# Will this change to a Trainium2 kernel pass its check?

The kernel runs 3 model parts in a row (vith, minicpm2, bitnet) on the 8 cores of one Trainium2 chip. It is written with Tile and Bass and kept as a source tree under src/, which a build step joins into one file. The check builds it, runs it in the instruction-level simulator with the race detector on, and compares the outputs with a reference. The source before the change passes.

## The change

~~~diff
--- a/src/bitnet/attention.py
+++ b/src/bitnet/attention.py
@@ -31,7 +31,7 @@
     for at, heads, b in pairs():
         nc.tensor.matmul(cols[:, heads, b], lhsT=kT[:, at, :], rhs=q[:, heads, b], start=True, stop=True)
     new = k.scratch((P, c.HEADS, SEQ), F32, "row32", 3)
-    nc.gpsimd.tensor_mul(by_group(new[:]), by_group(q), grouped(k.buf("b_turned")[:, c.HEADS :, :]))
+    nc.vector.tensor_mul(by_group(new[:]), by_group(q), grouped(k.buf("b_turned")[:, c.HEADS :, :]))
     flat = k.scratch((PAST, c.HEADS, SEQ), F32, "row32", 3)
     nc.vector.tensor_copy(flat[:], cols)
     rows = k.bank("sc", (HALF, 2, PAST + 1))
--- a/src/bitnet/plan.py
+++ b/src/bitnet/plan.py
@@ -22,8 +22,8 @@
     a.buf("b_wqkv", (P, c.TILES, Q_OWN + 2 * KV_OWN), BF16, "m_qkvA", "b_qkv")
     a.buf("b_wo", (P, c.TILES, Q_OWN), BF16, "m_ffnA2", "b_out")
     a.buf("b_wg", (P, c.TILES, FF_OWN), BF16, "m_ffnA2", "b_ffn")
-    a.buf("b_wu", (P, c.TILES, FF_OWN), BF16, "m_ffnB2", "b_ffn", over="m_wgu")
-    a.buf("b_wd", (c.FF_P, CORES, c.FF_TILES, Q_OWN), BF16, "m_ffnB", "end")
+    a.buf("b_wu", (P, c.TILES, FF_OWN), BF16, "m_ffnB2", "b_ffn", over="v_hidden")
+    a.buf("b_wd", (c.FF_P, CORES, c.FF_TILES, Q_OWN), BF16, "m_ffnB2", "end")
     a.buf("b_rope", (P, P), BF16, "start", "b_attn")
     a.buf("b_gm", (c.T, Q_OWN), BF16, "start", "b_out")
     a.buf("b_rms", (P, c.T), F32, "b_out", "b_ffn")
--- a/src/common/arena.py
+++ b/src/common/arena.py
@@ -42,7 +42,7 @@
         b = self.buffers[name] = Buffer(name, tuple(shape), dtype, self.at[first], self.at[last], over)
         if over:
             base = self.buffers[over]
-            assert base.last < b.first and b.bytes <= base.bytes, name
+            assert max(base.last, base.held) < b.first and b.bytes <= base.bytes, name
             base.held = b.last
     def solve(self):
         rng, best = random.Random(1), None
--- a/src/common/matmul.py
+++ b/src/common/matmul.py
@@ -3,8 +3,8 @@
     for i, (lhsT, rhs) in enumerate(pairs):
         inst = nc.tensor.matmul(out, lhsT=lhsT, rhs=rhs, start=i == 0, stop=i == last)
     return inst
-def keep_warm(k, n, ring="sc"):
-    out = k.bank(ring, (128, 512))
+def keep_warm(k, n):
+    out = k.bank("sc", (128, 512))
     for _ in range(n):
         k.nc.tensor.matmul(out, lhsT=k.buf("ident")[:], rhs=k.buf("warm")[:], start=True, stop=True)
 def fold(nc, out, ident, parts):
--- a/src/common/softmax.py
+++ b/src/common/softmax.py
@@ -1,6 +1,5 @@
 from dataclasses import dataclass
 from src.common.dims import ACT, ALU, AX, BF16, F32, P
-from src.common.matmul import keep_warm
 @dataclass
 class Item:
     t: int
@@ -38,7 +37,6 @@
             exponentials(k, it, rows[it.t].total(it.h))
         if it := at(i - 1):
             turn(k, it)
-        keep_warm(k, 1, "mm")
         if it := at(i - 2):
             rows[it.t].mix(it, values)
             if it.h == heads - 1:
--- a/src/minicpm2/plan.py
+++ b/src/minicpm2/plan.py
@@ -22,8 +22,8 @@
     a.buf("m_wqkv", (P, c.TILES, Q + 2 * K), BF16, "v_attn", "m_qkvB")
     for half in range(2):
         a.buf(f"m_wo{half}", (P, c.TILES // 2, c.D), BF16, "v_attn", "m_ffnA")
-    a.buf("m_wgu", (P, 2, c.TILES, c.FF_TILES * c.FF_P), BF16, "v_ffnA", "m_ffnB")
-    a.buf("m_wdown", (c.FF_P, c.FF_TILES, c.D), BF16, "v_ffnB", "m_ffnB2")
+    a.buf("m_wgu", (P, 2, c.TILES, c.FF_TILES * c.FF_P), BF16, "m_qkvA", "m_ffnB", over="v_hidden")
+    a.buf("m_wdown", (c.FF_P, c.FF_TILES, c.D), BF16, "v_ffnA", "m_ffnB2")
     a.buf("m_qA", (P, c.T), BF16, "m_qkvA", "m_qkvB")
     a.buf("m_qB", (c.HD, c.T), BF16, "m_qkvA", "m_qkvB")
     a.buf("m_kk", (P, c.T), BF16, "m_qkvA", "m_qkvB")
--- a/src/schedule.py
+++ b/src/schedule.py
@@ -7,7 +7,7 @@
 from src.bitnet import qkv as b_qkv
 from src.bitnet import rope as b_rope
 from src.common import consts, vectors
-from src.common.exchange import Wire, box
+from src.common.exchange import Wire
 from src.common.groups import A, B
 from src.common.matmul import keep_warm
 from src.common.order import gpsimd_behind
@@ -55,6 +55,7 @@
     b_rope.load(k)
     b_out_proj.load_gain(k)
     stream.issue(v_plan.LOADS)
+    v_plan.load_hidden(k, stream)
     consts.make(k)
     v_norm_in.load_own_rows(k, pid)
     stats = [v_norm_in.statistics(k, t) for t in A.range]
@@ -83,24 +84,23 @@
     warm = lambda times, n: (call(keep_warm, k, n) for _ in range(times))
     v_ffn.fold_bias(k)
     run(v_out_proj.project(k, A))
-    run(weave(v_out_proj.normalize(k, A), *spread(chain(*warm(3, 4)), 1, times=3)))
+    run(weave(v_out_proj.normalize(k, A), *spread(chain(*warm(3, 2)), 1, times=3)))
     run(v_out_proj.project(k, B))
-    run(weave(v_out_proj.normalize(k, B), *spread(chain(*warm(3, 4)), 1, times=3)))
+    run(weave(v_out_proj.normalize(k, B), *spread(chain(*warm(3, 2)), 1, times=3)))
     keep_warm(k, 6)
 def vith_to_minicpm2(k, stream):
     keys = b_cache.turn_keys(k)
-    m_plan.load_hidden(k, stream)
+    stream.issue(m_plan.DOWN_LOADS)
     run(weave(v_ffn.run(k, A), *spread(keys, 3, times=7)))
-    stream.issue(m_plan.DOWN_LOADS)
     first = chain(call(v_handover.finish, k, A), m_norm_in.run(k, A))
     run(weave(v_ffn.run(k, B), *spread(keys, 1, times=8), (6, first, 0)))
-    keep_warm(k, 8)
     stream.trickle(6)
+    m_plan.load_hidden(k, stream)
     stream.issue(b_plan.LOADS[:3])
+    keep_warm(k, 4)
     run(m_qkv.heads(k, A), call(v_handover.finish, k, B), m_norm_in.run(k, B))
     run(weave(m_attention.run(k, A), (3, v_handover.rows(k, A), 0)))
 def minicpm2_to_bitnet(k, stream):
-    keep_warm(k, 6)
     b_cache.load_values(k, stream)
     run(m_qkv.heads(k, B))
     run(m_out_proj.project(k, A))
@@ -108,11 +108,10 @@
     second, loads = m_out_proj.normalize(k, B), call(stream.issue, b_plan.LOADS[3:5])
     store = chain(call(gpsimd_behind, k, k.buf("m_x1B")[:, 0, :]), call(v_handover.store, k))
     run(weave(m_ffn.run(k, A), (3, chain(m_out_proj.project(k, B), loads, store), 0), *spread(second, 4)))
-    b_plan.load_down(k, stream)
     first = chain(call(m_handover.finish, k, A), b_norm_in.run(k))
-    ffn = [(6, first, 0), (8, m_handover.turn_rows(k, A), 0), (9, call(stream.issue, b_plan.LOADS[5:]), 0)]
-    ffn += [(9, call(b_norm_in.send_rows, k), 0)]
-    run(weave(m_ffn.run(k, B), *ffn))
+    loads = chain(call(stream.issue, b_plan.LOADS[5:]), call(b_plan.load_down, k, stream))
+    ffn = [(6, first, 0), (8, m_handover.turn_rows(k, A), 0), (9, loads, 0)]
+    run(weave(m_ffn.run(k, B), *ffn, (9, call(b_norm_in.send_rows, k), 0)))
 def bitnet(k):
     b_norm_in.in_order(k)
     b_qkv.run(k)
@@ -121,20 +120,19 @@
     m_handover.store(k, A)
     b_attention.run(k)
     b_attention.send(k)
-    keep_warm(k, 8)
-    m_handover.finish(k, B)
-    run(m_handover.turn_rows(k, B))
+    keep_warm(k, 4)
     b_out_proj.project(k)
     b_out_proj.send(k)
-    keep_warm(k, 16)
+    m_handover.finish(k, B)
+    keep_warm(k, 3)
     b_out_proj.turn(k)
     b_out_proj.inverse_rms(k)
-    m_handover.send_rows(k, B)
     b_ffn.up(k)
     b_ffn.send(k)
-    keep_warm(k, 22)
-    gpsimd_behind(k, box(k, "B1", 1))
+    run(m_handover.turn_rows(k, B))
+    m_handover.send_rows(k, B)
+    keep_warm(k, 8)
+    b_ffn.down(k)
     m_handover.store(k, B)
-    b_ffn.down(k)
     b_ffn.output(k, k.outs[2])
 
--- a/src/vith/ffn.py
+++ b/src/vith/ffn.py
@@ -3,9 +3,10 @@
 from src.common.exchange import box, scatter_tiles
 from src.common.groups import by_owner
 from src.common.matmul import accumulate
+from src.vith import plan
 from src.vith.config import C as c
 def fold_bias(k):
-    nc, w, n = k.nc, k.buf("v_wup"), c.FF_TILES
+    nc, w, n = k.nc, plan.w_up(k), c.FF_TILES
     b = k.scratch((P, c.TILES), BF16, "v_bm", 1)
     nc.vector.tensor_copy(b[:], vectors.cols(k, "vith_b_m"))
     acc = k.bank("st", (P, n))
@@ -14,15 +15,16 @@
     nc.vector.tensor_add(k.buf("v_bup")[:], acc, vectors.cols(k, "vith_b_up"))
 def up(k, g):
     nc, h, hid = k.nc, box(k, f"{g.name}0", CORES, c.TILES, g.mine), k.buf(f"v_hid{g.name}")
+    w_up = plan.w_up(k)
     for f in range(c.FF_TILES):
         acc = k.bank("mm", (P, g.tokens))
         cols = slice(f * P, (f + 1) * P)
-        accumulate(nc, acc, [(k.buf("v_wup")[:, i, cols], by_owner(h, i)) for i in range(c.TILES)])
+        accumulate(nc, acc, [(w_up[:, i, cols], by_owner(h, i)) for i in range(c.TILES)])
         nc.scalar.activation(hid[:, f, :], acc, ACT.Gelu_apprx_tanh, bias=k.buf("v_bup")[:, f : f + 1])
         yield
 def run(k, g):
     part = k.buf("v_part")
     yield from up(k, g)
-    yield from down.partial(k, c, k.buf(f"v_hid{g.name}"), k.buf("v_wdown"), part)
+    yield from down.partial(k, c, k.buf(f"v_hid{g.name}"), plan.w_down(k), part)
     scatter_tiles(k, box(k, f"{g.name}1", CORES, c.TILES, g.mine), part[:])
 
--- a/src/vith/plan.py
+++ b/src/vith/plan.py
@@ -22,8 +22,6 @@
 ]
 LOADS = [
     Load("v_wo", "vith_w_o", "(p k) n -> p k n"),
-    Load("v_wup", "vith_w_up"),
-    Load("v_wdown", "vith_w_down"),
 ]
 def plan(a):
     a.buf("v_x", (P, CHUNKS, c.D), BF16, "start", "v_qkv")
@@ -37,8 +35,7 @@
     for w in ("v_wq", "v_wk", "v_wv"):
         a.buf(w, (P, c.TILES, c.COLS), BF16, "start", "v_qkv")
     a.buf("v_wo", (P, c.TILES, c.D), BF16, "start", "v_out")
-    a.buf("v_wup", (P, c.TILES, c.FF_TILES * P), BF16, "start", "v_ffnB")
-    a.buf("v_wdown", (P, c.FF_TILES, c.D), BF16, "start", "v_ffnB")
+    a.buf("v_hidden", (P, 2, c.FF_TILES * c.D), BF16, "start", "v_ffnB")
     a.buf("v_qT", (c.HD, c.HEADS, c.T), BF16, "v_qkv", "v_attn")
     a.buf("v_kT", (c.HD, c.HEADS, c.T), BF16, "v_qkv", "v_attn")
     a.buf("v_v", (P, CHUNKS, c.COLS), BF16, "v_qkv", "v_attn")
@@ -53,4 +50,11 @@
         a.buf(f"v_h2{g.name}", (P, c.TILES, n), BF16, "v_out", ffn)
         a.buf(f"v_hid{g.name}", (P, c.FF_TILES, g.tokens), BF16, ffn, ffn)
         a.buf(f"v_rows{g.name}", (n, c.D), BF16, after, "m_qkvB")
+def w_up(k):
+    return k.buf("v_hidden")[:, 0, :].rearrange("p (k n) -> p k n", k=c.TILES)
+def w_down(k):
+    return k.buf("v_hidden")[:, 1, :].rearrange("p (k n) -> p k n", k=c.FF_TILES)
+def load_hidden(k, stream):
+    pairs = ((w_up(k), "vith_w_up"), (w_down(k), "vith_w_down"))
+    stream.fill(k.buf("v_hidden"), [(w, k.ins[n].rearrange("(k p) n -> p k n", p=P)) for w, n in pairs])
 
~~~

## Review

The diff moves loads, keep_warm calls, and the store, send_rows and finish steps of minicpm2's handover in src/schedule.py, and drops gpsimd_behind on box B1. In what order do these steps stand before the change in src/schedule.py, from the loads to the end?

~~~text
$ cat -n src/schedule.py | sed -n '28,107p'
28	from src.vith import norm_in as v_norm_in
29	from src.vith import out_proj as v_out_proj
30	from src.vith import plan as v_plan
31	from src.vith import qkv as v_qkv
32	from src.vith.config import C as V
33	PHASES = [
34	    "start", "v_qkv", "v_attn", "v_out", "v_ffnA", "v_ffnB",
35	    "m_qkvA", "m_qkvB", "m_ffnA", "m_ffnA2", "m_ffnB", "m_ffnB2", "b_qkv", "b_attn", "b_out", "b_ffn", "end",
36	]
37	DRAM = {"y0": (V.T, V.D), "y1": (M.T, M.D)}
38	SENDS = 25
39	def program(k, stack):
40	    stream = Stream(k)
41	    vith_start(k, stream)
42	    k.wire = Wire(k, stack, SENDS, DRAM)
43	    vith_middle(k, stream)
44	    vith_to_minicpm2(k, stream)
45	    minicpm2_to_bitnet(k, stream)
46	    bitnet(k)
47	def vith_start(k, stream):
48	    pid = k.nc.gpsimd.partition_id()
49	    v_norm_in.load(k)
50	    v_norm_in.load_gains(k)
51	    stream.issue(v_plan.QKV_LOADS)
52	    v_norm_in.load_bias(k)
53	    vectors.load(k)
54	    m_rope.load(k)
55	    b_rope.load(k)
56	    b_out_proj.load_gain(k)
57	    stream.issue(v_plan.LOADS)
58	    consts.make(k)
59	    v_norm_in.load_own_rows(k, pid)
60	    stats = [v_norm_in.statistics(k, t) for t in A.range]
61	    for t, (low, r) in zip(A.range, stats):
62	        v_norm_in.apply(k, t, low, r)
63	    stats = [v_norm_in.statistics(k, t) for t in B.range[:1]]
64	    keep_warm(k, 12)
65	    v_norm_in.prepare(k)
66	    v_norm_in.turn(k, A)
67	    stats += [v_norm_in.statistics(k, t) for t in B.range[1:]]
68	    for t, (low, r) in zip(B.range, stats):
69	        v_norm_in.apply(k, t, low, r)
70	    vectors.turn(k)
71	    v_qkv.prepare(k)
72	    run(v_qkv.run(k, A))
73	    v_norm_in.turn(k, B)
74	    small = chain(*(call(v_norm_in.turn_own_rows, k, g) for g in (A, B)), m_rope.make(k), call(b_rope.make, k))
75	    run(weave(v_qkv.run(k, B), *spread(small, 2)))
76	def vith_middle(k, stream):
77	    b_cache.load_keys(k, stream)
78	    stream.issue(m_plan.LOADS)
79	    stream.trickle(3)
80	    for half in range(2):
81	        m_plan.load_out(k, stream, half)
82	    run(v_attention.run(k))
83	    warm = lambda times, n: (call(keep_warm, k, n) for _ in range(times))
84	    v_ffn.fold_bias(k)
85	    run(v_out_proj.project(k, A))
86	    run(weave(v_out_proj.normalize(k, A), *spread(chain(*warm(3, 4)), 1, times=3)))
87	    run(v_out_proj.project(k, B))
88	    run(weave(v_out_proj.normalize(k, B), *spread(chain(*warm(3, 4)), 1, times=3)))
89	    keep_warm(k, 6)
90	def vith_to_minicpm2(k, stream):
91	    keys = b_cache.turn_keys(k)
92	    m_plan.load_hidden(k, stream)
93	    run(weave(v_ffn.run(k, A), *spread(keys, 3, times=7)))
94	    stream.issue(m_plan.DOWN_LOADS)
95	    first = chain(call(v_handover.finish, k, A), m_norm_in.run(k, A))
96	    run(weave(v_ffn.run(k, B), *spread(keys, 1, times=8), (6, first, 0)))
97	    keep_warm(k, 8)
98	    stream.trickle(6)
99	    stream.issue(b_plan.LOADS[:3])
100	    run(m_qkv.heads(k, A), call(v_handover.finish, k, B), m_norm_in.run(k, B))
101	    run(weave(m_attention.run(k, A), (3, v_handover.rows(k, A), 0)))
102	def minicpm2_to_bitnet(k, stream):
103	    keep_warm(k, 6)
104	    b_cache.load_values(k, stream)
105	    run(m_qkv.heads(k, B))
106	    run(m_out_proj.project(k, A))
107	    run(weave(m_attention.run(k, B), *spread(m_out_proj.normalize(k, A), 1), (6, v_handover.rows(k, B), 0)))
~~~

Lines 90-107 showed load_hidden before v_ffn.run for A, and v_handover.finish(B) after DOWN_LOADS; lines after 107 were not shown, though the diff prints bitnet's part. The imported Wire and box point to src/common/exchange.py. Which semaphores do sends and receives use, and what does gpsimd or box order?

~~~text
$ cat -n src/common/exchange.py | sed -n '1,80p'
1	from dataclasses import dataclass
2	from src.common.dims import BF16, F32, P, WORLD
3	BOXES = {
4	    "A0": (P, 3072),
5	    "A1": (P, 3840),
6	    "B0": (P, 3072),
7	    "B1": (P, 3072),
8	    "X": (P, 320),
9	}
10	SUMS = "sums"
11	def plan(arena, first, last):
12	    for name, (p, cols) in BOXES.items():
13	        arena.buf(f"box_{name}", (p, cols), BF16, first, last)
14	    arena.buf(f"box_{SUMS}", (P, 8), F32, first, last)
15	@dataclass
16	class Move:
17	    out: object
18	    src: object
19	    how: dict
20	def gather(out, src, pattern):
21	    return Move(out, src, dict(repeat=pattern))
22	def scatter(out, src, pattern):
23	    return Move(out, src, dict(rearrange=pattern))
24	class Wire:
25	    def __init__(self, k, stack, sends, dram):
26	        self.dram = {name: k.nc.dram_tensor(name, list(shape), BF16) for name, shape in dram.items()}
27	        boxes = [k.buf(f"box_{name}")[:] for name in (*BOXES, SUMS)]
28	        whole = [t[tuple(slice(None) for _ in t.shape)] for t in self.dram.values()]
29	        self.cc = stack.enter_context(k.tc.collective(replica_groups=WORLD, shared_outs=[*boxes, *whole], sems=sends))
30	        self.sems = list(self.cc.sems)
31	    def take(self):
32	        return self.sems.pop(0)
33	    def send(self, *moves):
34	        sem, total = self.take(), 0
35	        for m in moves:
36	            total += self.cc.remote_dma_broadcast_einops(m.out, m.src, remote_sem=sem, **m.how)
37	        self.cc.wait_inc(sem, total, acquire=[m.out for m in moves])
38	def box(k, name, *dims):
39	    n, letters = 1, "abcd"[: len(dims)]
40	    for d in dims:
41	        n *= d
42	    v = k.buf(f"box_{name}")[:, :n]
43	    if len(dims) == 1:
44	        return v
45	    sizes = dict(zip(letters[:-1], dims))
46	    return v.rearrange(f"p ({' '.join(letters)}) -> p {' '.join(letters)}", **sizes)
47	def gather_tiles(k, out, src):
48	    flat = src.rearrange("p m t -> p (m t)")
49	    k.wire.send(gather(out.rearrange("p r m t -> p r (m t)"), flat, "R p f -> S p R f"))
50	def scatter_tiles(k, out, src):
51	    flat = lambda t: t.rearrange("p r m t -> p r (m t)")
52	    k.wire.send(scatter(flat(out), flat(src), "R p S f -> S p R f"))
53	def scatter_mix(k, out, src):
54	    k.wire.send(scatter(out, src, "R (S j) t n -> S (t j) R n"))
~~~

The schedule lines named the stream object and its issue and trickle; the diff moves fills and makes load_hidden use v_hidden. Where in src are Stream, gpsimd_behind, load_hidden, load_down, v_wup, v_wdown, m_wgu and handover's finish, store and send_rows set or used?

~~~text
$ grep -rnE 'class Stream|gpsimd_behind|load_hidden|load_down|v_wup|v_wdown|m_wgu|b_wu|b_wd|m_wdown|def (finish|store|send_rows|turn_rows|rows|fill|issue|trickle)|keep_warm' src
src/minicpm2/handover.py:6:def finish(k, g):
src/minicpm2/handover.py:9:def turn_rows(k, g):
src/minicpm2/handover.py:11:def send_rows(k, g):
src/minicpm2/handover.py:13:def store(k, g):
src/minicpm2/plan.py:15:DOWN_LOADS = [Load("m_wdown", "minicpm2_w_down", p=c.FF_P)]
src/minicpm2/plan.py:25:    a.buf("m_wgu", (P, 2, c.TILES, c.FF_TILES * c.FF_P), BF16, "v_ffnA", "m_ffnB")
src/minicpm2/plan.py:26:    a.buf("m_wdown", (c.FF_P, c.FF_TILES, c.D), BF16, "v_ffnB", "m_ffnB2")
src/minicpm2/plan.py:47:def load_hidden(k, stream):
src/minicpm2/plan.py:48:    tile = k.buf("m_wgu")
src/minicpm2/ffn.py:13:            w = k.buf("m_wgu")[:, i]
src/minicpm2/ffn.py:24:    yield from down.partial(k, c, k.buf(f"m_hid{g.name}"), k.buf("m_wdown"), part)
src/schedule.py:12:from src.common.matmul import keep_warm
src/schedule.py:13:from src.common.order import gpsimd_behind
src/schedule.py:64:    keep_warm(k, 12)
src/schedule.py:83:    warm = lambda times, n: (call(keep_warm, k, n) for _ in range(times))
src/schedule.py:89:    keep_warm(k, 6)
src/schedule.py:92:    m_plan.load_hidden(k, stream)
src/schedule.py:97:    keep_warm(k, 8)
src/schedule.py:103:    keep_warm(k, 6)
src/schedule.py:109:    store = chain(call(gpsimd_behind, k, k.buf("m_x1B")[:, 0, :]), call(v_handover.store, k))
src/schedule.py:111:    b_plan.load_down(k, stream)
src/schedule.py:124:    keep_warm(k, 8)
src/schedule.py:129:    keep_warm(k, 16)
src/schedule.py:135:    keep_warm(k, 22)
src/schedule.py:136:    gpsimd_behind(k, box(k, "B1", 1))
src/common/output.py:3:def send_rows(k, rows, g, name):
src/common/output.py:8:def store_rows(k, out, g, name):
src/common/stream.py:13:class Stream:
src/common/stream.py:18:    def trickle(self, depth):
src/common/stream.py:20:    def fill(self, tile, copies):
src/common/stream.py:32:    def issue(self, loads):
src/common/order.py:1:def gpsimd_behind(k, value):
src/common/root.py:23:def store(k, out, buffer):
src/common/matmul.py:6:def keep_warm(k, n, ring="sc"):
src/common/softmax.py:3:from src.common.matmul import keep_warm
src/common/softmax.py:41:        keep_warm(k, 1, "mm")
src/vith/handover.py:7:def finish(k, g):
src/vith/handover.py:13:def rows(k, g):
src/vith/handover.py:17:def store(k):
src/vith/norm_in.py:5:from src.common.matmul import keep_warm
(56 lines in all)
~~~

Lines 33-37 of exchange.py showed Wire.send taking a fresh semaphore per send and acquiring the local box, but nothing that waits for remote readers. Which file names each box, and which step writes or reads it, so that a moved finish may read a box a later send overwrites?

~~~text
$ grep -rnE 'box\(|wire\.|scatter_tiles|gather_tiles|scatter_mix|gather\(|scatter\(' src
src/minicpm2/handover.py:7:    acc = down.folded(k, box(k, f"{g.name}1", CORES, c.TILES, g.mine))
src/minicpm2/norm_in.py:3:from src.common.exchange import box, gather_tiles
src/minicpm2/norm_in.py:8:    gather_tiles(k, box(k, f"{g.name}0", CORES, c.TILES, g.mine), h)
src/minicpm2/attention.py:3:from src.common.exchange import box, scatter_mix
src/minicpm2/attention.py:20:            out = box(k, f"{g.name}1", CORES, c.COLS)[: g.mine]
src/minicpm2/attention.py:21:            scatter_mix(k, out, mix[:])
src/minicpm2/ffn.py:3:from src.common.exchange import box, scatter_tiles
src/minicpm2/ffn.py:8:    nc, h, hid = k.nc, box(k, f"{g.name}0", CORES, c.TILES, g.mine), k.buf(f"m_hid{g.name}")
src/minicpm2/ffn.py:25:    scatter_tiles(k, box(k, f"{g.name}1", CORES, c.TILES, g.mine), part[:])
src/minicpm2/out_proj.py:3:from src.common.exchange import box, gather_tiles
src/minicpm2/out_proj.py:6:    mix = box(k, f"{g.name}1", c.D)[: g.mine]
src/minicpm2/out_proj.py:11:    gather_tiles(k, box(k, f"{g.name}0", CORES, c.TILES, g.mine), h2)
src/minicpm2/qkv.py:9:    nc, w, hg, kk = k.nc, k.buf("m_wqkv"), box(k, f"{g.name}0", CORES, c.TILES, g.mine), k.buf("m_kk")
src/minicpm2/qkv.py:22:    nc, w, hg = k.nc, k.buf("m_wqkv"), box(k, f"{g.name}0", CORES, c.TILES, g.mine)
src/schedule.py:136:    gpsimd_behind(k, box(k, "B1", 1))
src/common/output.py:4:    every = k.wire.dram[name]
src/common/output.py:9:    root.store(k, out[g.cols, :], k.wire.dram[name][g.cols, :])
src/common/root.py:10:    sem, cc = k.wire.take(), k.wire.cc
src/common/exchange.py:20:def gather(out, src, pattern):
src/common/exchange.py:22:def scatter(out, src, pattern):
src/common/exchange.py:38:def box(k, name, *dims):
src/common/exchange.py:47:def gather_tiles(k, out, src):
src/common/exchange.py:49:    k.wire.send(gather(out.rearrange("p r m t -> p r (m t)"), flat, "R p f -> S p R f"))
src/common/exchange.py:50:def scatter_tiles(k, out, src):
src/common/exchange.py:52:    k.wire.send(scatter(flat(out), flat(src), "R p S f -> S p R f"))
src/common/exchange.py:53:def scatter_mix(k, out, src):
src/common/exchange.py:54:    k.wire.send(scatter(out, src, "R (S j) t n -> S (t j) R n"))
src/vith/handover.py:9:    acc = down.folded(k, box(k, f"{g.name}1", CORES, c.TILES, g.mine))
src/vith/attention.py:3:from src.common.exchange import box, scatter_mix
src/vith/attention.py:22:    out = box(k, f"{g.name}1", CORES, c.COLS)[: g.mine]
src/vith/attention.py:23:    scatter_mix(k, out, k.buf(f"v_mix{g.name}")[:])
src/vith/ffn.py:3:from src.common.exchange import box, scatter_tiles
src/vith/ffn.py:16:    nc, h, hid = k.nc, box(k, f"{g.name}0", CORES, c.TILES, g.mine), k.buf(f"v_hid{g.name}")
src/vith/ffn.py:27:    scatter_tiles(k, box(k, f"{g.name}1", CORES, c.TILES, g.mine), part[:])
src/vith/out_proj.py:3:from src.common.exchange import box, gather_tiles
src/vith/out_proj.py:6:    mix = box(k, f"{g.name}1", c.D)[: g.mine]
src/vith/out_proj.py:11:    gather_tiles(k, box(k, f"{g.name}0", CORES, c.TILES, g.mine), k.buf(f"v_h2{g.name}")[:])
src/bitnet/norm_in.py:6:from src.common.exchange import box, gather_tiles, scatter
src/bitnet/norm_in.py:13:    gather_tiles(k, box(k, "A0", CORES, c.TILES, OWN), h)
src/bitnet/norm_in.py:17:    k.wire.send(scatter(box(k, "X", Q_OWN), rows, "R j (S n) -> S (R j) n"))
(55 lines in all)
~~~

The earlier result listed minicpm2's handover.py with finish, turn_rows, send_rows and store at lines 6-13, and order.py with gpsimd_behind. The list of keep_warm lines was cut. What do the bodies in handover.py say that the diff's moved calls do?

~~~text
$ grep -rnE . src/minicpm2/handover.py
1:from src.common import down, output, transpose
2:from src.common.dims import CORES
3:from src.common.exchange import box
4:from src.common.residual import add_scaled
5:from src.minicpm2.config import C as c
6:def finish(k, g):
7:    acc = down.folded(k, box(k, f"{g.name}1", CORES, c.TILES, g.mine))
8:    add_scaled(k, k.buf(f"m_y{g.name}")[:], acc, c.Y_SCALE, k.buf(f"m_x1{g.name}")[:])
9:def turn_rows(k, g):
10:    yield from transpose.to_rows(k, k.buf(f"m_rows{g.name}"), k.buf(f"m_y{g.name}"))
11:def send_rows(k, g):
12:    output.send_rows(k, k.buf(f"m_rows{g.name}")[:, : c.D], g, "y1")
13:def store(k, g):
14:    output.store_rows(k, k.outs[1], g, "y1")
~~~

The diff changes the order in the bitnet part of src/schedule.py: finish(B) moves behind b_out_proj.send, and box B1 loses gpsimd_behind. Which boxes do up, send and down of b_ffn read and write in src/bitnet/ffn.py?

~~~text
$ cat -n src/bitnet/ffn.py | sed -n '1,60p'
1	from src.bitnet import out_proj
2	from src.bitnet.config import C as c
3	from src.bitnet.config import FF_LAST, FF_OWN, Q_OWN
4	from src.common import root
5	from src.common.dims import ALU, CORES, F32
6	from src.common.exchange import box, gather
7	from src.common.matmul import accumulate
8	def tiles():
9	    return [(f * c.FF_P, min(c.FF_P, FF_OWN - f * c.FF_P)) for f in range(c.FF_TILES)]
10	def parts():
11	    return [(c.FF_P, slice(0, c.FF_TILES - 1)), (FF_LAST, slice(c.FF_TILES - 1, c.FF_TILES))]
12	def product(k, w):
13	    nc, h, acc = k.nc, k.buf("b_h2T"), k.bank("mm", (c.FF_P, c.FF_TILES, c.T))
14	    for f, (at, n) in enumerate(tiles()):
15	        accumulate(nc, acc[:n, f, :], [(k.buf(w)[:, m, at : at + n], h[:, m, :]) for m in range(c.TILES)])
16	    return acc
17	def up(k):
18	    nc, hid = k.nc, k.buf("b_hid")
19	    a, b = (k.scratch((c.FF_P, c.FF_TILES, c.T), F32, "row32", 3) for _ in range(2))
20	    gate = product(k, "b_wg")
21	    out_proj.spread_rms(k)
22	    factor = [(n, f, k.buf("b_rms")[:n, :].unsqueeze(1).broadcast_to([n, f.stop - f.start, c.T])) for n, f in parts()]
23	    for n, f, r in factor:
24	        nc.vector.scalar_tensor_tensor(a[:n, f, :], gate[:n, f, :], 0.0, r, ALU.max, ALU.mult)
25	        nc.scalar.square(a[:n, f, :], a[:n, f, :])
26	        nc.vector.tensor_mul(a[:n, f, :], a[:n, f, :], r)
27	    rise = product(k, "b_wu")
28	    for n, f, r in factor:
29	        nc.vector.tensor_mul(hid[:n, f, :], a[:n, f, :], rise[:n, f, :])
30	def send(k):
31	    moves, every = [], box(k, "B1", CORES, c.FF_TILES, c.T)
32	    for n, f in parts():
33	        flat = lambda t: t.rearrange("p f t -> p (f t)")
34	        out = every[:n, :, f, :].rearrange("p r f t -> p r (f t)")
35	        moves.append(gather(out, flat(k.buf("b_hid")[:n, f, :]), "R p f -> S p R f"))
36	    k.wire.send(*moves)
37	def down(k):
38	    hid, w, acc = box(k, "B1", CORES, c.FF_TILES, c.T), k.buf("b_wd"), k.bank("mm", (c.T, Q_OWN))
39	    pairs = [(hid[:n, r, f, :], w[:n, r, f, :]) for f, (_, n) in enumerate(tiles()) for r in range(CORES)]
40	    accumulate(k.nc, acc, pairs)
41	    k.nc.vector.tensor_add(k.buf("b_y2")[:], acc, k.buf("b_x1")[:])
42	def output(k, out):
43	    every = box(k, "B0", CORES, Q_OWN)[: c.T]
44	    k.nc.scalar.copy(every[:, 0, :], k.buf("b_y2")[:])
45	    root.send(k, [(lambda rank: every[:, rank, :], k.buf("b_y2")[:])], own=False)
46	    k.nc.sync.dma_start(out=out[:, :], in_=every.rearrange("p r n -> p (r n)"))
~~~

B1 is read by finish for group B (minicpm2/handover.py line 7) and written on all cores by b_ffn send (ffn.py lines 31-36), and the diff now places finish after b_out_proj.send. Hazards: B1 overwrite, the reordered gpsimd stores, arena overlap, ring sc banks. What does src/bitnet/out_proj.py send, and does inverse_rms or turn exchange anything?

~~~text
$ cat -n src/bitnet/out_proj.py | sed -n '1,70p'
1	from src.bitnet.config import C as c
2	from src.bitnet.config import Q_OWN, SEQ
3	from src.common import norms
4	from src.common.dims import ACT, ALU, AX, BF16, CORES, F32, P
5	from src.common.exchange import SUMS, box, gather
6	from src.common.matmul import accumulate
7	def load_gain(k):
8	    k.nc.sync.dma_start(out=k.buf("b_gm")[:], in_=k.ins["bitnet_g_m"].partition_broadcast(c.T))
9	def project(k):
10	    nc, mixT, x1 = k.nc, k.buf("b_mixT"), k.buf("b_x1")
11	    src = box(k, "A0", CORES, c.HEADS, SEQ).rearrange("p r h b -> p h r b")
12	    out = mixT[:].rearrange("p h (r b) -> p h r b", b=SEQ)
13	    half = c.HEADS // 2
14	    nc.vector.tensor_copy(out[:, :half], src[:, :half])
15	    nc.scalar.copy(out[:, half:], src[:, half:])
16	    acc = k.bank("mm", (c.T, Q_OWN))
17	    accumulate(nc, acc, [(mixT[:, h, :], k.buf("b_wo")[:, h, :]) for h in range(c.HEADS)])
18	    nc.vector.tensor_add(x1[:], acc, box(k, "X", Q_OWN)[: c.T])
19	    nc.vector.tensor_mul(k.buf("b_x1h")[:], x1[:], k.buf("b_gm")[:])
20	    sq = k.scratch((c.T, Q_OWN), F32, "row32", 3)
21	    nc.scalar.activation(sq[:], x1[:], ACT.Square, accum_out=k.buf("b_ssq")[:])
22	def send(k):
23	    rows = gather(box(k, "B0", CORES, Q_OWN)[: c.T], k.buf("b_x1h")[:], "R p n -> S p R n")
24	    sums = k.buf(f"box_{SUMS}")[: c.T, :].unsqueeze(2)
25	    k.wire.send(rows, gather(sums, k.buf("b_ssq")[:], "R p n -> S p R n"))
26	def turn(k):
27	    nc, rows, cols, step = k.nc, box(k, "B0", c.D)[: c.T, :], k.buf("b_h2T"), c.TILES // 4
28	    for n, a in enumerate(range(0, c.TILES, step)):
29	        ps = k.bank("sc", (P, step, c.T), BF16)
30	        for i in range(step):
31	            nc.tensor.transpose(ps[:, i, :], rows[:, a + i :: c.TILES], k.buf("ident")[: c.T, : c.T])
32	        k.copy(cols[:, a : a + step, :], ps)
33	def inverse_rms(k):
34	    nc = k.nc
35	    total = k.scratch((c.T, 1), F32, "b_r", 1)
36	    nc.vector.tensor_reduce(total[:], k.buf(f"box_{SUMS}")[: c.T, :], AX.X, ALU.add)
37	    r = norms.inverse_root(k, total[:], c.D, c.EPS)
38	    nc.vector.tensor_scalar_mul(k.buf("b_rms_diag")[:], k.buf("ident32")[: c.T, : c.T], r)
39	def spread_rms(k):
40	    out = k.bank("st", (P, c.T))
41	    k.nc.tensor.matmul(out, lhsT=k.buf("ones32")[: c.T, :], rhs=k.buf("b_rms_diag")[:], start=True, stop=True)
42	    k.nc.scalar.copy(k.buf("b_rms")[:], out)
~~~

Wire.send (exchange.py lines 33-37) ends in remote_dma_broadcast_einops and wait_inc with acquire, and neither line showed a handshake with the reader. Where in the libraries are these and the collective defined, and where is a release or readiness of a shared output described?

~~~text
$ grep -rnE 'remote_dma_broadcast_einops|def wait_inc|def collective|shared_outs' lib/concourse
(library or docs, not printed)
~~~

Neither turn (lines 26-32) nor inverse_rms (lines 33-38) exchanges anything; send (lines 22-25) gathers b_x1h and b_ssq before the moved finish. The library grep pointed to integration.py line 7088. From handover.py line 7: which engine reads box B1 in src/common/down.py, and does it copy it first?

~~~text
$ cat -n src/common/down.py | sed -n '1,40p'
1	from src.common.dims import CORES, P
2	from src.common.matmul import accumulate, fold
3	PAIR = 2
4	def partial(k, cfg, hid, w, part):
5	    tokens = hid.shape[2]
6	    for a in range(0, cfg.TILES, PAIR):
7	        acc = k.bank("mm", (P, PAIR, tokens))
8	        for m in range(PAIR):
9	            cols = slice((a + m) * P, (a + m + 1) * P)
10	            accumulate(k.nc, acc[:, m, :], [(w[: cfg.FF_P, f, cols], hid[: cfg.FF_P, f, :]) for f in range(cfg.FF_TILES)])
11	        out = part[:, :, a : a + PAIR, :].rearrange("p s m t -> p m s t")
12	        k.copy(out, acc.rearrange("p m (s t) -> p m s t", s=CORES))
13	        yield
14	def folded(k, recv):
15	    tiles, mine = recv.shape[2], recv.shape[3]
16	    acc = k.bank("mm", (P, tiles, mine))
17	    fold(k.nc, acc.rearrange("p m t -> p (m t)"), k.buf("ident")[:], [recv[:, r, :, :].rearrange("p m t -> p (m t)") for r in range(CORES)])
18	    return acc
~~~

The library grep pointed to integration.py line 7088, where collective is defined, and nothing read so far shows whether a sender waits for the readers of a remote shared output. What does its text say about overwriting a shared output that another core may still be reading?

~~~text
$ cat -n lib/concourse/kernels/custom_comms/integration.py | sed -n '7088,7160p'
(library or docs, not printed)
~~~

That function is the routed collective, so it does not show the rule for Wire's tc.collective (exchange.py line 29). down.py lines 14-18 hand box B1 straight to fold, without a prior copy. What do the documentation pages say of acquire, shared_outs or overwriting an output another core still reads?

~~~text
$ grep -rnE 'shared_outs|wait_inc|acquire=|(overwrit|reuse|still read).*(peer|remote|core|rank)|(peer|remote|rank).*(overwrit|reuse|still read)' docs
(library or docs, not printed)
~~~

The documentation grep pointed to 02-tile.md lines 87, 120, 328 and 329. Does the passage around lines 318-345 show a wait for remote readers before each later send?

~~~text
$ cat -n docs/trainium-docs/programming-models/02-tile.md | sed -n '290,350p'
(library or docs, not printed)
~~~

The passage at 02-tile.md lines 290-350 did not show a wait for remote readers before each send. The B1 overwrite therefore stays unguarded on the lines read. Open are the arena placement, output.py and root.py, and the stream queue, none of which were read. Does the run report the B1 overwrite as a data race?

## Verdict

1. The change moves m_handover.finish for B from before b_out_proj.project to after b_out_proj.send. It also moves loads, shares v_hidden with m_wgu and b_wu, and drops the gpsimd_behind on box B1.
2. finish for B folds box B1 directly (minicpm2/handover.py line 7, down.py lines 14-18). b_ffn.send gathers b_hid into B1 of every core (bitnet/ffn.py lines 30-36). Both views start at column 0 (exchange.py line 42).
3. Before, a core traced the fold ahead of project and of its own b_out_proj.send. A peer needs that send's B0 and sums data for turn and inverse_rms (bitnet/out_proj.py lines 22-38), so its b_ffn.send came after the fold.
4. Now a core sends B0 and sums first and folds B1 later. turn and inverse_rms exchange nothing. Wire.send takes a fresh semaphore and declares its arrivals by wait_inc with acquire= (exchange.py lines 33-37); no wait for a remote reader is visible there. A fast peer may overwrite B1 while a slower core still folds it. This hazard weighs most and likely fires as a data race.
5. Open: arena placement and the v_hidden sizes, the stream's queue, and the store order in output.py and root.py were not read. The assert in the diff of arena.py guards the reuse of v_hidden; a failure there is likely less probable than step 4.

Forecast: data race.

## The check

~~~text
tile_stack_vith_minicpm2_bitnet.py: 48 modules, 1565 lines
E   concourse.bass_interp.WorkerRaceCondition: Worker process crashed during simulation: 1 (exit code 1), 2 (exit code 1), 3 (exit code -15), 5 (exit code -15), 7 (exit code 1), 8 (exit code 1)
E   Worker 1 raised bass_rust.RaceCondition: Multi-core race on box_B1_672: prior op issued by core 0, current op issued by core 2 (detected on core 0)
E   WRITE(box_B1_672) without proper synchronization with prior op READ(box_B1_672) which is core 0 PE instruction #3935, but this WRITE is only synchronized with core 0 PE instructions through #3929.
E   Prior Instruction I-4351 :  PE Matmult out=[dt.float32@mm_4348_set:[[512, 128], [1, 384]]] in=[dt.bfloat16@box_B1_672_set+768:[[3072, 128], [1, 384]], dt.bfloat16@ident_232_set:[[128, 128], [1, 128]]] start_tensor_calc=False stop_tensor_calc=False tile_size=(128, 128) tile_position=(0, 0) ldweights=False  layer=timed_kernel
E   Current Instruction I-4577 :  PL RemoteDMABroadcastHostgenTriggerAnt wait:S[DVE_88]>=241 out=[dt.bfloat16@box_B1_672_set:[[3072, 128], [384, 8], [1, 288]]] in=[dt.bfloat16@b_hid_4400_set:[[384, 128], [1, 288]]] contiguous_bytes=576 remote_sem=136 remote_sem_name=collective_22_88 local_sem_update=SyncUpdate(sync_type='semaphore', id=157, ant_name='DMAHOSTGEN1_88', update_mode='sem-add-imm', update_value=16, update_reg=None) src_stride_d=0 src_stride_i=262144 src_stride_j=0 dst_stride_s=768 dst_stride_i=262144 dst_stride_j=0 dim_i=128 dim_j=1 dst_shared=False cce=0 cce_dtype=0 replica_group_size=8 port_peer_only=False  layer=timed_kernel
E   Prior READ AP: PhysicalAccessPattern(ap=[[3072, 128], [1, 384]], offset=768, dtype=dt.bfloat16, dynamic_ap_info=None, memref='box_B1_672', memsetref='box_B1_672_set', shape_register=None, bass_ap=None)
E   Current WRITE AP: PhysicalAccessPattern(ap=[[3072, 128], [1, 288]], offset=768, dtype=dt.bfloat16, dynamic_ap_info=None, memref='box_B1_672', memsetref='box_B1_672_set', shape_register=None, bass_ap=None)
E   Shadow view of prior READ:2012
E   Shadow view of current WRITE:2776
E   Prior Instruction Traceback:
E     File "test_sim_stack_vith_minicpm2_bitnet.py", line 1161, in test_tile_stack_vith_minicpm2_bitnet
E       _rtest()
E     File "test_sim_stack_vith_minicpm2_bitnet.py", line 867, in test_tile_stack_vith_minicpm2_bitnet
E       _ret = tile_stack_vith_minicpm2_bitnet_kernel(tc, ins, outs)
E     File "src/main.py:30, in tile_stack_vith_minicpm2_bitnet_kernel
E       schedule__program(common_kernel__Kernel(tc, ins, outs, arena, banks, small), stack)
E     File "src/schedule.py:46, in schedule__program
E       schedule__bitnet(k)
E     File "src/schedule.py:126, in schedule__bitnet
E       minicpm2_handover__finish(k, common_groups__B)
E     File "src/minicpm2/handover.py:7, in minicpm2_handover__finish
E       acc = common_down__folded(k, common_exchange__box(k, f"{g.name}1", common_dims__CORES, minicpm2_config__C.TILES, g.mine))
E     File "src/common/down.py:17, in common_down__folded
E       common_matmul__fold(k.nc, acc.rearrange("p m t -> p (m t)"), k.buf("ident")[:], [recv[:, r, :, :].rearrange("p m t -> p (m t)") for r in range(common_dims__CORES)])
E     File "src/common/matmul.py:11, in common_matmul__fold
E       common_matmul__accumulate(nc, out, [(ident, p) for p in parts])
E     File "src/common/matmul.py:4, in common_matmul__accumulate
E       inst = nc.tensor.matmul(out, lhsT=lhsT, rhs=rhs, start=i == 0, stop=i == last)
E   Current Instruction Traceback:
E     File "test_sim_stack_vith_minicpm2_bitnet.py", line 1161, in test_tile_stack_vith_minicpm2_bitnet
E       _rtest()
E     File "test_sim_stack_vith_minicpm2_bitnet.py", line 867, in test_tile_stack_vith_minicpm2_bitnet
E       _ret = tile_stack_vith_minicpm2_bitnet_kernel(tc, ins, outs)
E     File "src/main.py:30, in tile_stack_vith_minicpm2_bitnet_kernel
E       schedule__program(common_kernel__Kernel(tc, ins, outs, arena, banks, small), stack)
E     File "src/schedule.py:46, in schedule__program
E       schedule__bitnet(k)
E     File "src/schedule.py:131, in schedule__bitnet
E       bitnet_ffn__send(k)
E     File "src/bitnet/ffn.py:36, in bitnet_ffn__send
...
E       trigger = self.tc.nc.gpsimd.remote_dma_broadcast_einops(
E     File "concourse/bass.py", line 830, in remote_dma_broadcast_einops
E   (The other workers' errors are in this exception's `raised`, and on stderr.)
1 failed
~~~

## Finding the cause

The run answered yes: core 2's b_ffn.send writes box_B1 of core 0 without being synchronized with the read in core 0's fold from schedule.py line 126. Where do the changed lines of schedule.py place finish, project and send, and which line can be copied for a patch?

~~~text
$ cat -n src/schedule.py | sed -n '88,140p'
88	    run(v_out_proj.project(k, B))
89	    run(weave(v_out_proj.normalize(k, B), *spread(chain(*warm(3, 2)), 1, times=3)))
90	    keep_warm(k, 6)
91	def vith_to_minicpm2(k, stream):
92	    keys = b_cache.turn_keys(k)
93	    stream.issue(m_plan.DOWN_LOADS)
94	    run(weave(v_ffn.run(k, A), *spread(keys, 3, times=7)))
95	    first = chain(call(v_handover.finish, k, A), m_norm_in.run(k, A))
96	    run(weave(v_ffn.run(k, B), *spread(keys, 1, times=8), (6, first, 0)))
97	    stream.trickle(6)
98	    m_plan.load_hidden(k, stream)
99	    stream.issue(b_plan.LOADS[:3])
100	    keep_warm(k, 4)
101	    run(m_qkv.heads(k, A), call(v_handover.finish, k, B), m_norm_in.run(k, B))
102	    run(weave(m_attention.run(k, A), (3, v_handover.rows(k, A), 0)))
103	def minicpm2_to_bitnet(k, stream):
104	    b_cache.load_values(k, stream)
105	    run(m_qkv.heads(k, B))
106	    run(m_out_proj.project(k, A))
107	    run(weave(m_attention.run(k, B), *spread(m_out_proj.normalize(k, A), 1), (6, v_handover.rows(k, B), 0)))
108	    second, loads = m_out_proj.normalize(k, B), call(stream.issue, b_plan.LOADS[3:5])
109	    store = chain(call(gpsimd_behind, k, k.buf("m_x1B")[:, 0, :]), call(v_handover.store, k))
110	    run(weave(m_ffn.run(k, A), (3, chain(m_out_proj.project(k, B), loads, store), 0), *spread(second, 4)))
111	    first = chain(call(m_handover.finish, k, A), b_norm_in.run(k))
112	    loads = chain(call(stream.issue, b_plan.LOADS[5:]), call(b_plan.load_down, k, stream))
113	    ffn = [(6, first, 0), (8, m_handover.turn_rows(k, A), 0), (9, loads, 0)]
114	    run(weave(m_ffn.run(k, B), *ffn, (9, call(b_norm_in.send_rows, k), 0)))
115	def bitnet(k):
116	    b_norm_in.in_order(k)
117	    b_qkv.run(k)
118	    b_qkv.send(k)
119	    m_handover.send_rows(k, A)
120	    m_handover.store(k, A)
121	    b_attention.run(k)
122	    b_attention.send(k)
123	    keep_warm(k, 4)
124	    b_out_proj.project(k)
125	    b_out_proj.send(k)
126	    m_handover.finish(k, B)
127	    keep_warm(k, 3)
128	    b_out_proj.turn(k)
129	    b_out_proj.inverse_rms(k)
130	    b_ffn.up(k)
131	    b_ffn.send(k)
132	    run(m_handover.turn_rows(k, B))
133	    m_handover.send_rows(k, B)
134	    keep_warm(k, 8)
135	    b_ffn.down(k)
136	    m_handover.store(k, B)
137	    b_ffn.output(k, k.outs[2])
~~~

Worker 1's message named box_B1 at schedule.py lines 126 and 131; the other crashed workers' messages were cut. Which tiles and cores do the race messages in check.log name, and do any name another box or another kind of error?

~~~text
$ grep -rnE 'raised |Race on|race on|without proper synchronization|Error:' check.log
32:bass_rust.RaceCondition: Multi-core race on box_B1_672: prior op issued by core 2, current op issued by core 4 (detected on core 2)
102:bass_rust.RaceCondition: Multi-core race on box_B1_672: prior op issued by core 4, current op issued by core 2 (detected on core 4)
172:bass_rust.RaceCondition: Multi-core race on box_B1_672: prior op issued by core 1, current op issued by core 2 (detected on core 1)
242:bass_rust.RaceCondition: Multi-core race on box_B1_672: prior op issued by core 6, current op issued by core 2 (detected on core 6)
312:bass_rust.RaceCondition: Multi-core race on box_B1_672: prior op issued by core 7, current op issued by core 2 (detected on core 7)
382:bass_rust.RaceCondition: Multi-core race on box_B1_672: prior op issued by core 0, current op issued by core 2 (detected on core 0)
451:E   Worker 1 raised bass_rust.RaceCondition: Multi-core race on box_B1_672: prior op issued by core 0, current op issued by core 2 (detected on core 0)
452:E   WRITE(box_B1_672) without proper synchronization with prior op READ(box_B1_672) which is core 0 PE instruction #3935, but this WRITE is only synchronized with core 0 PE instructions through #3929.
~~~

The diff also drops gpsimd_behind before the store of minicpm2's group B, and root.py and output.py stayed unread before the verdict. What does root.py wait for and which engine's queue carries the store that the diff moved behind down?

~~~text
$ cat -n src/common/root.py | sed -n '1,40p'
1	from concourse import mybir
2	from concourse.replica_groups import get_cc_xor_peer_info
3	from src.common.dims import CORES
4	NODE = 128
5	def arms(k):
6	    for arm in k.tc.SwitchCoreId([mybir.EngineType.Pool], n=NODE):
7	        rank = arm.logical % CORES
8	        yield rank, get_cc_xor_peer_info(arm.logical, rank)
9	def send(k, moves, own=True):
10	    sem, cc = k.wire.take(), k.wire.cc
11	    for rank, peer in arms(k):
12	        if rank:
13	            for out_of, src in moves:
14	                cc.remote_dma(
15	                    out_of(rank), src, remote_sem=sem,
16	                    pid=peer.peer_pid, routing_id=peer.peer_routing_id, dma_engine_mask=peer.peer_dma_mask,
17	                )
18	        else:
19	            total = sum(bin(get_cc_xor_peer_info(r, r).peer_dma_mask).count("1") for r in range(1, CORES)) * len(moves)
20	            cc.wait_inc(sem, total, acquire=[out_of(r) for r in range(1, CORES) for out_of, _ in moves])
21	            for out_of, src in moves if own else ():
22	                k.nc.gpsimd.dma_start(out=out_of(0), in_=src)
23	def store(k, out, buffer):
24	    for rank, _ in arms(k):
25	        if rank == 0:
26	            k.nc.gpsimd.dma_start(out=out, in_=buffer)
~~~

The grep over src named src/common/output.py with send_rows at line 3 and store_rows at line 8, the bodies behind the moved calls in schedule.py. Which boxes or DRAM tensors do they touch, and does anything there depend on when finish for B runs?

~~~text
$ cat -n src/common/output.py | sed -n '1,12p'
1	from src.common import root
2	from src.common.dims import OWN, P
3	def send_rows(k, rows, g, name):
4	    every = k.wire.dram[name]
5	    def place(t):
6	        return lambda rank: every[t * P + rank * OWN : t * P + (rank + 1) * OWN, :]
7	    root.send(k, [(place(t), rows[i * OWN : (i + 1) * OWN, :]) for i, t in enumerate(g.range)])
8	def store_rows(k, out, g, name):
9	    root.store(k, out[g.cols, :], k.wire.dram[name][g.cols, :])
~~~

The traceback led from finish through matmul.py lines 11 and 4 to PE matmuls. Do those matmuls stand on the same engine as the matmuls of b_out_proj.project, so that tracing finish ahead of project orders the fold before project's result?

~~~text
$ cat -n src/common/matmul.py | sed -n '1,14p'
1	def accumulate(nc, out, pairs):
2	    last, inst = len(pairs) - 1, None
3	    for i, (lhsT, rhs) in enumerate(pairs):
4	        inst = nc.tensor.matmul(out, lhsT=lhsT, rhs=rhs, start=i == 0, stop=i == last)
5	    return inst
6	def keep_warm(k, n):
7	    out = k.bank("sc", (128, 512))
8	    for _ in range(n):
9	        k.nc.tensor.matmul(out, lhsT=k.buf("ident")[:], rhs=k.buf("warm")[:], start=True, stop=True)
10	def fold(nc, out, ident, parts):
11	    accumulate(nc, out, [(ident, p) for p in parts])
~~~

The grep in check.log lists races on box_B1 alone; for core 0 it shows the PE read and synchronization through #3929. output.py moves its rows through DRAM and names no box. matmul.py lines 4 and 11 put fold and project's matmuls on nc.tensor. Does tracing finish ahead of project again order every core's fold before a peer's write?

The message names core 2's write of box_B1 in b_ffn.send (schedule.py line 131, ffn.py line 36) against core 0's PE read in the fold of m_handover.finish for B (line 126, down.py line 17). PE read #3935 lies beyond #3929, the last PE instruction that the write is synchronized with. The change moved finish behind b_out_proj.send (line 125). Each core's send carries b_x1h and b_ssq, which come from project's PE result, so a peer that received them is ordered behind project's matmuls on that PE. The fold now follows that point; turn, inverse_rms and up send nothing back, so a fast peer may overwrite B1. Before, finish stood ahead of project, and the same send vouched for the fold.

~~~diff
--- a/src/schedule.py
+++ b/src/schedule.py
@@ -121,9 +121,9 @@
     b_attention.run(k)
     b_attention.send(k)
     keep_warm(k, 4)
+    m_handover.finish(k, B)
     b_out_proj.project(k)
     b_out_proj.send(k)
-    m_handover.finish(k, B)
     keep_warm(k, 3)
     b_out_proj.turn(k)
     b_out_proj.inverse_rms(k)
~~~

The race on box_B1 will likely disappear, since the fold precedes project on PE and the b_out_proj send waits for project's result. The check likely passes; the arena and the later turn_rows and send_rows keep the places that the change gave them.

~~~text
tile_stack_vith_minicpm2_bitnet.py: 48 modules, 1565 lines
Relative error of output 0 in the simulator: 3.509e-03
Relative error of output 1 in the simulator: 3.940e-03
Relative error of output 2 in the simulator: 6.534e-03
1 passed
~~~

The fix was run again with one part left out at a time (lines of the changed kernel):
- src/schedule.py:124: needed; without it: E   AssertionError: Releasing unallocated Tile BassTileRelease(name='I-5670', opcode='TileRelease', engine=EngineType.SP, debug=OpDebugInfo(op_name=None, tensorizer_id=None, filename='
- src/schedule.py:126: needed; without it: E   concourse.bass_interp.WorkerRaceCondition: Worker process crashed during simulation: 1 (exit code 1), 2 (exit code 1), 3 (exit code 1), 4 (exit code 1), 5 (exit code 1), 6 (exit code 1), 7 (exit c

## Why

In src/schedule.py the change traced m_handover.finish for group B after b_out_proj.send. Its fold reads box_B1 on PE (src/common/down.py line 17), and b_ffn.send gathers b_hid into box_B1 of every core (src/bitnet/ffn.py lines 30-36). The failing run reports a RaceCondition: core 2's write against core 0's PE read #3935, synchronized only through #3929. b_out_proj.send carries b_x1h and b_ssq, both derived from project's PE result; with the fold behind it, its arrival no longer covered that fold. Moving finish back before project, with the change's other edits kept, gave a run that passed. In these runs, box_B1 raced when the fold was traced after b_out_proj.send, and the check passed with the fold ahead of project and that send, as in the original source.

Read before the verdict: src/schedule.py:28-107, src/common/exchange.py:1-80, src/bitnet/ffn.py:1-60, src/bitnet/out_proj.py:1-70, src/common/down.py:1-40, lib/concourse/kernels/custom_comms/integration.py:7088-7160, docs/trainium-docs/programming-models/02-tile.md:290-350.
